# Will this change to a Trainium2 kernel pass its check?

The kernel runs 3 model parts in a row (loftr, citri, dsdec) on the 8 cores of one Trainium2 chip. It is written with Tile and Bass and kept as a source tree under src/, which a build step joins into one file. The check builds it, runs it in the instruction-level simulator with the race detector on, and compares the outputs with a reference. The source before the change passes.

## The change

~~~diff
--- a/src/common/exchange.py
+++ b/src/common/exchange.py
@@ -13,8 +13,8 @@
     links.wait_inc(links.sems[sem], inc, acquire=[out])
 def gather(k, sem, out, mine, last=False):
     _broadcast(k, sem, out, mine, last, repeat="R p f -> S p R f")
-def scatter(k, sem, out, mine, last=False):
-    _broadcast(k, sem, out, mine, last, rearrange="R p S f -> S p R f")
+def scatter(k, sem, out, mine, pattern="R p S f -> S p R f", last=False):
+    _broadcast(k, sem, out, mine, last, rearrange=pattern)
 def arms(k):
     for arm in k.tc.SwitchCoreId([POOL]):
         rank = arm.logical % CORES
--- a/src/common/stream.py
+++ b/src/common/stream.py
@@ -1,4 +1,4 @@
-RING = 8
+RING = 4
 class Stream:
     def __init__(self, k):
         self.k, self.next = k, 0
@@ -15,6 +15,9 @@
                 engine.dma_start(out=out, in_=source).then_inc(sem, 16)
                 count[sem.name] = count.get(sem.name, 0) + 16
                 done.setdefault((sem, count[sem.name]), []).append(k[slot][:])
+    def pause(self, landing):
+        sync = self.k.nc.sync
+        sync.keepalive_nop([sync.lower_ap(self.k[landing][:])])
     def group(self, name, engine, loads):
         k, done = self.k, {}
         sem = k.tc.alloc_semaphore(name)
--- a/src/common/vectors.py
+++ b/src/common/vectors.py
@@ -5,16 +5,17 @@
 LATE = {"citri_g_a0": 8, "citri_b_a0": 8, "citri_b_up0": 16, "citri_b_down0": 8, "citri_b_sq0": 1, "dsdec_g_a": 16,
         "dsdec_g_m": 16, "spare": 1}
 ROWS = EARLY | LATE
-FIRST, COUNT = sum(EARLY.values()), sum(ROWS.values())
+FIRST, SECOND = sum(EARLY.values()), sum(LATE.values())
 TAPS = 11 * 8
 BIAS = [("loftr_b_k", 0), ("loftr_b_v", 0), ("loftr_b_o", 0), ("loftr_b_mdown", 0), ("citri_b_down0", 0),
         ("citri_b_down0", 512), ("citri_b_ex0", 0), ("citri_b_ex0", 512)]
 def slots():
     return [
         Slot("vec_rows", (128, 128), BF16, "const", 2816, "load", "keys"),
+        Slot("vec_rows2", (128, 128), BF16, "const", 6592, "load", "query"),
         Slot("tap_rows", (128, 128), BF16, "const", 3072, "load", "taps"),
         Slot("vecs", (128, FIRST), F32, "const", 3328, "load", "end"),
-        Slot("vecs2", (128, COUNT - FIRST), F32, "const", 3456, "load", "end"),
+        Slot("vecs2", (128, SECOND), F32, "const", 3456, "load", "end"),
         Slot("taps", (128, TAPS), F32, "const", 3776, "load", "mlp"),
         Slot("bias", (8, 512), BF16, "const", 4160, "load", "end"),
     ]
@@ -30,21 +31,21 @@
     r = BIAS.index((name, 512 * i))
     loaded = 4 if r < 4 else 8
     return k.nc.tensor.matmul(out, k["pick"][0:loaded, r, 0:rows], k["bias"][0:loaded, cols], start=True, stop=False)
-def rows(k, names):
-    out = []
+def rows(k, slot, names):
+    out, at = [], 0
     for name in names:
-        at = sum(list(ROWS.values())[:list(ROWS).index(name)])
         source = k.ins["citri_b_sq0" if name == "spare" else name][:].rearrange("(r c) -> r c", c=128)
-        out.append(("vec_rows", k["vec_rows"][at:at + ROWS[name], :], source))
+        out.append((slot, k[slot][at:at + ROWS[name], :], source))
+        at += ROWS[name]
     return out
 def bias_rows(k, which):
     return [("bias", k["bias"][r:r + 1, :], k.ins[BIAS[r][0]][BIAS[r][1]:BIAS[r][1] + 512].rearrange("(r c) -> r c", r=1))
             for r in which]
 def taps(k):
     return [("tap_rows", k["tap_rows"][0:TAPS, :], k.ins["citri_taps0"][:, :].rearrange("j (c e) -> (j c) e", e=128))]
-def turn(k, s, rows, source, out, first, bank, *ready):
+def turn(k, s, rows, source, out, bank, *ready):
     nc, turned = k.nc, k.bank16(bank)
     wait(nc.tensor, *ready)
     wait(nc.vector, s.pe(nc.tensor.transpose(turned[:, 0:rows], k[source][0:rows, :], k["ident"][0:rows, 0:rows])))
-    return s.dve(nc.vector.tensor_copy(k[out][:, :], turned[:, first:rows]))
+    return s.dve(nc.vector.tensor_copy(k[out][:, :], turned[:, 0:rows]))
 
--- a/src/dsdec/absorb.py
+++ b/src/dsdec/absorb.py
@@ -1,13 +1,13 @@
 from src.common.sync import wait
 from src.common.names import ALU
-from src.dsdec.config import LATC, NOPE, OWN_HEADS, PAD, PARTS, QUERY, ROT, SEQS, TOKENS
-from src.dsdec.project import OUT, TURN
+from src.dsdec.config import KV, LATC, NOPE, OWN_HEADS, PAD, PARTS, QUERY, ROT, SEQS, TOKENS
+from src.dsdec.project import FRESH, OUT, TURN
 from src.dsdec.rotate import rotate
-TURNED, LATENT, ROTATED = TURN[0], (6, 1), 2
+TURNED, LATENT, ROTATED = TURN[0], (6, 3), 2
 def fill(k, s, *names):
     for name in names:
         s.pool(k.nc.gpsimd.memset(k[name][:, :, TOKENS:PAD] if name == "hT1" else k[name][:], 0.0))
-def run(k, s, query, root):
+def run(k, s, query, root, fresh):
     nc, v, a, factor = k.nc, k.nc.vector, k.nc.scalar, k["small"][:, 3:4]
     q = k.bank(OUT)[:, 0:QUERY]
     wait(v, query, root)
@@ -17,6 +17,8 @@
     m = s.pe(nc.tensor.transpose(ps, k["qn"][:, :], k["ident"][:, :]))
     wait(a, m)
     m = s.act(a.copy(k["qnT"][:, :, :].rearrange("p h t -> p (h t)"), ps))
+    wait(v, fresh)
+    s.dve(v.tensor_scalar(k["kvs"][:, :], k.bank(FRESH)[0:TOKENS, 0:KV], k["small"][0:TOKENS, 3:4], None, ALU.mult))
     turned = rotate(k, s, q[:, NOPE:].rearrange("p (h e) -> p h e", e=32), 128, factor, k["qc"], k["qs"], k["qr"])
     wait(nc.tensor, m)
     msg = k["msg_q"][:, :, :].rearrange("p s (h c j) -> p s h c j", h=OWN_HEADS, c=PARTS)
--- a/src/dsdec/config.py
+++ b/src/dsdec/config.py
@@ -5,6 +5,7 @@
 QUERY = NOPE + ROT
 LAT, LATC = 512, 4
 PAST, PASTC = 512, 4
+KV = (512 + ROT) // 8
 PARTS = LATC + 1
 ROWS = SEQS * HEADS
 SLICE, PART = WIDTH // 8, 128
--- a/src/dsdec/fresh.py
+++ b/src/dsdec/fresh.py
@@ -1,40 +1,26 @@
-from concourse import bass
 from src.common import norms
 from src.common.names import ACT, ALU
 from src.common.sync import wait
-from src.dsdec.config import CHUNKS, EPS, LAT, LATC, ROT, SEQS, TOKENS
+from src.dsdec.config import EPS, LAT, LATC, ROT, SEQS
 from src.dsdec.rotate import rotate
-DOWN, ANGLE, PICK, TURN = 0, 1, 3, 4
-def run(k, s):
+TURN = 1
+def normed(k, s):
     nc, v, small = k.nc, k.nc.vector, k["small"]
-    m = s.dve(v.tensor_copy(k["hown"][:, :, :], k["hT1"][:, :, bass.ds(k.rank * SEQS, SEQS)]))
-    pick = k.bank(PICK)[0:SEQS, 0:1]
-    wait(v, s.pe(nc.tensor.matmul(pick, k["mine"][:, :], small[0:TOKENS, 3:4], start=True, stop=True)))
-    own = s.dve(v.tensor_copy(small[0:SEQS, 4:5], pick))
-    down, angle = k.bank(DOWN)[0:SEQS, :], k.bank(ANGLE)[0:SEQS, 0:ROT]
-    wait(nc.tensor, m)
-    for c in range(CHUNKS):
-        w = k[f"w_kv{c // 8}"][:, c % 8, :]
-        nc.tensor.matmul(down, k["hown"][:, c, :], w[:, 0:LAT], start=c == 0, stop=c == CHUNKS - 1)
-        m = nc.tensor.matmul(angle, k["hown"][:, c, :], w[:, LAT:], start=c == 0, stop=c == CHUNKS - 1)
-    m = s.pe(m)
-    wait(nc.scalar, m, own)
-    sq = s.act(nc.scalar.activation(k["junk"][0:SEQS, 0:LAT], down, ACT.Square, scale=small[0:SEQS, 4:5],
-                                    accum_out=small[0:SEQS, 5:6]))
-    wait(v, m, own)
-    turned = rotate(k, s, angle.rearrange("p (h e) -> p h e", e=32), SEQS, small[0:SEQS, 4:5], k["kc"], k["ks"], k["rotn"])
+    down = k["land_k"][:, :, :].rearrange("j r c -> j (r c)")
+    sq = s.act(nc.scalar.activation(k["junk"][0:SEQS, 0:LAT], down[:, 0:LAT], ACT.Square, accum_out=small[0:SEQS, 5:6]))
+    angle = down[:, LAT:].rearrange("p (h e) -> p h e", e=32)
+    turned = rotate(k, s, angle, SEQS, 1.0, k["kc"], k["ks"], k["rotn"])
     wait(v, sq)
     m = s.dve(v.tensor_scalar(small[0:SEQS, 6:7], small[0:SEQS, 5:6], 1.0 / LAT, EPS, ALU.mult, ALU.add))
     wait(v, norms.root(k, s, small[0:SEQS, 7:8], small[0:SEQS, 6:7], k["half"][0:SEQS, :], m))
-    m = s.dve(v.tensor_tensor(small[0:SEQS, 8:9], small[0:SEQS, 7:8], small[0:SEQS, 4:5], ALU.mult))
-    wait(v, m)
-    m = s.dve(v.scalar_tensor_tensor(k["new"][:, :], down, small[0:SEQS, 8:9], k["g_c"][:, :], ALU.mult, ALU.mult))
-    ps = k.bank16(TURN)
-    wait(nc.tensor, m, turned)
+    return s.dve(v.scalar_tensor_tensor(k["new"][:, :], down[:, 0:LAT], small[0:SEQS, 7:8], k["g_c"][:, :], ALU.mult, ALU.mult)), turned
+def turned(k, s, new, rotated):
+    nc, v, ps = k.nc, k.nc.vector, k.bank16(TURN)
+    wait(nc.tensor, new, rotated)
     for c in range(LATC):
         nc.tensor.transpose(ps[:, 8 * c:8 * c + SEQS], k["new"][:, 128 * c:128 * c + 128], k["ident"][0:SEQS, 0:SEQS])
     wait(v, s.pe(nc.tensor.transpose(ps[0:ROT, 32:32 + SEQS], k["rotn"][:, :, :].rearrange("p h e -> p (h e)"),
                                      k["ident"][0:SEQS, 0:SEQS])))
     s.dve(v.tensor_copy(k["newT"][:, :, :], ps[:, 0:32].rearrange("p (c j) -> p c j", j=8)[:, :, 0:SEQS]))
-    s.dve(v.tensor_copy(k["rotnT"][:, :], ps[0:ROT, 32:32 + SEQS]))
+    return s.dve(v.tensor_copy(k["rotnT"][:, :], ps[0:ROT, 32:32 + SEQS]))
 
--- a/src/dsdec/load.py
+++ b/src/dsdec/load.py
@@ -7,13 +7,16 @@
     rot = k.ins["dsdec_rot_past"][:, :, :].rearrange("b (s p) c -> b p s c", p=128)
     out = [("rot", k["rot"][:, b, :, :], rot[b]) for b in range(SEQS)]
     return [(f"lat{b}", k[f"lat{b}"][:, :, :], lat[b]) for b in range(SEQS)] + out
+def by_heads(k, slot):
+    return [(slot, k[slot][:, :, :, :], k.ins["dsdec_" + slot][:, :, :].rearrange("(c p) h e -> p c h e", p=128))]
+def whole(k, slot, name):
+    return [(slot, k[slot][:, :, :], k.ins[name][:, :].rearrange("(c p) n -> p c n", p=128))]
 def early(k):
-    out = [("w_uk", k["w_uk"][:, :, :, :], k.ins["dsdec_w_uk"][:, :, :].rearrange("(c p) h e -> p c h e", p=128))]
-    return out + halves(k, "w_qd", "dsdec_w_q") + halves(k, "w_kv", "dsdec_w_kv") + halves(k, "w_gate", "dsdec_w_gate")
+    return by_heads(k, "w_uk") + whole(k, "w_kv", "dsdec_w_kv") + halves(k, "w_qd", "dsdec_w_q")
+def middle(k):
+    return by_heads(k, "w_uv") + halves(k, "w_gate", "dsdec_w_gate")
 def late(k):
-    out = [("w_uv", k["w_uv"][:, :, :, :], k.ins["dsdec_w_uv"][:, :, :].rearrange("(c p) h e -> p c h e", p=128))]
-    out.append(("w_od", k["w_od"][:, :, :], k.ins["dsdec_w_o"][:, :].rearrange("(c p) n -> p c n", p=128)))
-    return out + halves(k, "w_upd", "dsdec_w_up")
+    return whole(k, "w_od", "dsdec_w_o") + halves(k, "w_upd", "dsdec_w_up")
 def last(k):
     down, at, out = k.ins["dsdec_w_down"][:, :].rearrange("(r x) n -> x r n", r=8), 0, []
     for m, size in enumerate(PIECES):
--- a/src/dsdec/plan.py
+++ b/src/dsdec/plan.py
@@ -1,22 +1,22 @@
 from src.common.arena import Slot
 from src.common.names import BF16, F32
-from src.dsdec.config import (CHUNKS, HID, LATC, OWN_HEADS, PAD, PART, PARTS, PASTC, QUERY, ROWS, SEQS, SLICE, TOKENS)
+from src.dsdec.config import (CHUNKS, HID, KV, LATC, OWN_HEADS, PAD, PART, PARTS, PASTC, QUERY, ROWS, SEQS, SLICE, TOKENS)
 def weights():
     half = CHUNKS // 2
     lat = [Slot(f"lat{b}", (128, PASTC, 512), BF16, "latn", 4096 * b, "load", "context") for b in range(SEQS)]
     pairs = [Slot(f"{n}{i}", (128, half, cols), BF16, region, at + 2 * half * cols * i, first, last)
-             for n, cols, region, at, first, last in (("w_kv", 576, "wa", 12288, "conv", "fresh"),
-                                                      ("w_qd", OWN_HEADS * QUERY, "wa", 0, "up", "project"),
+             for n, cols, region, at, first, last in (("w_qd", OWN_HEADS * QUERY, "wa", 0, "up", "project"),
                                                       ("w_gate", HID, "diag", 0, "up", "ffn_up"),
-                                                      ("w_upd", HID, "cup", 0, "down", "ffn_up")) for i in range(2)]
+                                                      ("w_upd", HID, "wa", 14592, "conv", "ffn_up")) for i in range(2)]
     return lat + pairs + [
         Slot("rot", (128, SEQS, PASTC, 64), BF16, "latn", 24576, "load", "cache"),
         Slot("latT", (128, SEQS, LATC, 512), BF16, "latt", 0, "cache", "scores"),
         Slot("rotT", (64, SEQS, 512), BF16, "latt", 24576, "cache", "scores"),
+        Slot("w_kv", (128, CHUNKS, KV), BF16, "wa", 12288, "conv", "project"),
         Slot("w_uk", (128, LATC, OWN_HEADS, 128), BF16, "wa", 30720, "conv", "uk"),
         Slot("ukT", (128, OWN_HEADS, 512), BF16, "wa", 30720, "uk_out", "absorb"),
         Slot("w_od", (128, CHUNKS, SLICE), BF16, "cup", 11264, "down", "merge"),
-        Slot("w_uv", (128, LATC, OWN_HEADS, 128), BF16, "cup", 19456, "down", "mix_d"),
+        Slot("w_uv", (128, LATC, OWN_HEADS, 128), BF16, "wa", 25856, "conv", "mix_d"),
         Slot("w_downd", (128, 8, 3, SLICE), BF16, "cdown", 0, "kept", "ffn_down"),
         Slot("turns", (128, 2, 32), BF16, "const", 5184, "load", "end"),
         Slot("g_c", (SEQS, 512), BF16, "const", 5312, "load", "end"),
@@ -26,15 +26,16 @@
     message = OWN_HEADS * PARTS * SEQS, OWN_HEADS * LATC * SEQS
     return weights() + [
         Slot("xd", (TOKENS, 1024), BF16, w, 0, "kept", "merge"),
-        Slot("hT1", (128, CHUNKS, PAD), BF16, w, 2048, "kept", "fresh"),
-        Slot("hown", (128, CHUNKS, SEQS), BF16, w, 4096, "fresh", "fresh"),
-        Slot("qn", (128, 128), BF16, w, 4320, "absorb", "absorb"),
-        Slot("qc", (128, 2, 32), F32, w, 4576, "absorb", "absorb"),
-        Slot("qs", (128, 2, 32), F32, w, 4832, "absorb", "absorb"),
-        Slot("qr", (128, 2, 32), BF16, w, 5088, "absorb", "absorb"),
-        Slot("qnT", (128, 2, PAD), BF16, w, 5216, "absorb", "absorb"),
-        Slot("msg_q", (128, 8, message[0]), BF16, w, 5472, "kept", "absorb"),
-        Slot("land_q", (128, 8, message[0]), BF16, w, 6432, "kept", "scores"),
+        Slot("hT1", (128, CHUNKS, PAD), BF16, w, 2048, "kept", "project"),
+        Slot("kvs", (TOKENS, KV), F32, w, 4096, "absorb", "absorb"),
+        Slot("land_k", (SEQS, 8, KV), F32, c, 28672, "kept", "fresh"),
+        Slot("qn", (128, 128), BF16, w, 4384, "absorb", "absorb"),
+        Slot("qc", (128, 2, 32), F32, w, 4640, "absorb", "absorb"),
+        Slot("qs", (128, 2, 32), F32, w, 4896, "absorb", "absorb"),
+        Slot("qr", (128, 2, 32), BF16, w, 5152, "absorb", "absorb"),
+        Slot("qnT", (128, 2, PAD), BF16, w, 7616, "absorb", "absorb"),
+        Slot("msg_q", (128, 8, message[0]), BF16, w, 5504, "kept", "absorb"),
+        Slot("land_q", (128, 8, message[0]), BF16, w, 6496, "kept", "scores"),
         Slot("q32", (128, PARTS, SEQS, 32), BF16, w, 25600, "kept", "scores"),
         Slot("p32", (128, PASTC, SEQS, 32), BF16, w, 27520, "kept", "context"),
         Slot("land_x", (128, 8, PART), BF16, c, 21504, "kept", "ffn_up"),
--- a/src/dsdec/project.py
+++ b/src/dsdec/project.py
@@ -2,8 +2,8 @@
 from src.common.names import ACT, ALU
 from src.common.sync import wait
 from src.common.vectors import of
-from src.dsdec.config import CHUNKS, EPS, PAD, QUERY, TOKENS
-TURN, OUT, FOLD = (5, 6), 7, 0
+from src.dsdec.config import CHUNKS, EPS, KV, PAD, QUERY, TOKENS
+TURN, OUT, FOLD, FRESH = (5, 6), 7, 0, 1
 ORDER = [c + d for c in (0, 4) for d in (0, 1, 2, 3, 8, 9, 10, 11)]
 def factor(k, s, halves):
     nc, small = k.nc, k["small"]
@@ -38,9 +38,14 @@
     for n, c in enumerate(ORDER):
         if n % 8 == 0:
             wait(nc.tensor, turned[n // 8])
+        if n == 12:
+            root = fold(k, s, squares)
         for h in range(2):
             w = k[f"w_qd{c // 8}"][:, c % 8, QUERY * h:QUERY * h + QUERY]
             m = nc.tensor.matmul(out[PAD * h:PAD * h + PAD, 0:QUERY], k["hT1"][:, c, :], w, start=n == 0, stop=n == CHUNKS - 1,
                                  skip_group_check=True)
-    return s.pe(m), fold(k, s, squares)
+    query = s.pe(m)
+    for c in range(CHUNKS):
+        m = nc.tensor.matmul(k.bank(FRESH)[0:PAD, 0:KV], k["hT1"][:, c, :], k["w_kv"][:, c, :], start=c == 0, stop=c == CHUNKS - 1)
+    return query, root, s.pe(m)
 
--- a/src/dsdec/run.py
+++ b/src/dsdec/run.py
@@ -15,27 +15,34 @@
         absorb.fill(k, s, *names)
 def query(k):
     with Section(k, "dsdec_query",
-                 pe="pick bias land_hsum w_down0 w_down1 w_down2 w_down3 w_sq mean16 squeezed w_ex xd ident hT1 w_qd0 w_qd1 "
+                 pe="pick bias land_hsum w_down0 w_down1 w_down2 w_down3 w_sq mean16 squeezed w_ex xd ident hT1 w_qd0 w_qd1 w_kv "
                     "fold small qn ukT qnT qr b0 b1 b2 b3 b4 b5 b6 b7",
                  act="vecs2 squeezed sig xd squares small qnT msg_q primed half b1 b3 b4 b5 b6",
-                 dve="mean vecs2 mean16 y48 ls y48ls sig x48 xd hT1 small qn turns qc qs qr msg_q b0 b1 b2 b5 b6 b7",
+                 dve="mean vecs2 mean16 y48 ls y48ls sig x48 xd hT1 small qn kvs turns qc qs qr msg_q b0 b1 b2 b3 b5 b6 b7",
                  pool="small half") as s:
         scaled = finish.scaled(k, s)
-        halves = finish.kept(k, s, scaled, pool.run(k, s))
+        gates = pool.run(k, s)
+        for half in range(2):
+            s.early(("pe", s.count["pe"]), f"w_down{2 * half} w_down{2 * half + 1}")
+        halves = finish.kept(k, s, scaled, gates)
         absorb.run(k, s, *project.run(k, s, halves))
         warm.prime(k, s, ACT.Exp)
-def new_token(k):
-    with Section(k, "dsdec_fresh", pe="hown w_kv0 w_kv1 mine small new rotn ident b0 b1 b3 b4",
-                 act="junk small b0", pool="small half",
-                 dve="hT1 hown small turns kc ks rotn g_c new newT rotnT xd xs b0 b1 b3 b4") as s:
-        fresh.run(k, s)
+def wait_for_queries(k):
+    lists = cache.touched(range(11, 15))
+    with Section(k, "dsdec_wait", pe=lists["pe"], act=lists["act"], dve=lists["dve"] + " xd xs") as s:
+        cache.pieces(k, s, range(11, 15))
         merge.residual(k, s)
 def attend(k):
-    with Section(k, "dsdec_attend", pe=f"q32 qd latT rotT newT rotnT p spread spreadT new p32 ctx ident {LATS} b0 b2 b3 b4 b5 b6",
-                 act="land_q q32 p small spreadT primed half b2 b5", pool="land_q qd",
-                 dve="land_q q32 small dots owner spread p32 ctx msg_c b0 b2 b3 b4 b6") as s:
+    with Section(k, "dsdec_attend",
+                 pe=f"q32 qd latT rotT new newT rotn rotnT p spread spreadT p32 ctx ident {LATS} b0 b1 b2 b3 b4 b5 b6",
+                 act="land_q land_k junk q32 p small spreadT primed half b2 b5", pool="land_q qd small half",
+                 dve="land_q land_k q32 small turns kc ks rotn g_c new newT rotnT dots owner spread p32 ctx msg_c "
+                     "b0 b1 b2 b3 b4 b6") as s:
         ready, dense = scores.operands(k, s)
-        context.run(k, s, *scores.softmax(k, s, *scores.products(k, s, ready, dense)))
+        new = fresh.normed(k, s)
+        past = scores.past(k, s, ready)
+        new = scores.new(k, s, dense, fresh.turned(k, s, *new))
+        context.run(k, s, *scores.softmax(k, s, past, new))
         warm.prime(k, s, ACT.Silu)
 def values(k):
     with Section(k, "dsdec_values", pe="ident land_c w_uv b1 b7", dve="mixTd b1") as s:
--- a/src/dsdec/scores.py
+++ b/src/dsdec/scores.py
@@ -13,8 +13,8 @@
     odd = s.act(nc.scalar.copy(q32[:, 1, :, :, 16:32], halves[:, 1]))
     dense = s.pool(nc.gpsimd.tensor_copy(k["qd"][:, :, :].rearrange("p c (j x) -> p c j x", x=16), land.rearrange("p x c j -> p c j x")))
     return (even, odd), dense
-def products(k, s, ready, dense):
-    nc, out, new = k.nc, k.bank(PAST)[0:ROWS, :], k.bank(NEW)[0:ROWS, 0:SEQS]
+def past(k, s, ready):
+    nc, out = k.nc, k.bank(PAST)[0:ROWS, :]
     for t in range(2):
         wait(nc.tensor, ready[t])
         for c in range(PARTS):
@@ -23,12 +23,14 @@
                 cache = k["rotT"][:, j, :] if c == LATC else k["latT"][:, j, c, :]
                 m = nc.tensor.matmul(out[32 * g:32 * g + 32, :], part(k, "q32", c)[:, j, :], cache, start=t + c == 0,
                                      stop=t == 1 and c == PARTS - 1, skip_group_check=True)
-    past = s.pe(m)
-    wait(nc.tensor, dense)
+    return s.pe(m)
+def new(k, s, *ready):
+    nc, new = k.nc, k.bank(NEW)[0:ROWS, 0:SEQS]
+    wait(nc.tensor, *ready)
     for c in range(PARTS):
         m = nc.tensor.matmul(new, part(k, "qd", c), k["rotnT"][:, :] if c == LATC else k["newT"][:, c, :], start=c == 0,
                              stop=c == PARTS - 1)
-    return past, s.pe(m)
+    return s.pe(m)
 def softmax(k, s, past, new):
     v, a, small = k.nc.vector, k.nc.scalar, k["small"]
     out = k.bank(PAST)[0:ROWS, :]
--- a/src/loftr/run.py
+++ b/src/loftr/run.py
@@ -8,19 +8,20 @@
     with Section(k, "loftr_front",
                  pe="vec_rows tap_rows xna xnb hT ident pick bias w_k w_v ka kb vxa vxb b0 b1 b2 b3 b4 b5 b6 b7",
                  act="primed half hT vecs kma kea kmb keb vxa part b1 b4",
-                 dve="xa xb stats statsb stat_a stat_b xna xnb vecs vecs2 taps hT kma kmb kea keb ka kb vxb part b0 b2 b3 b5 b6 b7",
+                 dve="xa xb stats statsb stat_a stat_b xna xnb vecs hT kma kmb kea keb ka kb vxb part b0 b2 b3 b5 b7",
                  pool="stat_a stat_b half") as s:
         warm.prime(k, s, ACT.Exp)
-        early = vectors.turn(k, s, vectors.FIRST, "vec_rows", "vecs", 0, 7)
+        early = vectors.turn(k, s, vectors.FIRST, "vec_rows", "vecs", 7)
         warm.spin(k, 8, bank=6)
         ready = norm_in.run(k, s, early)
         keys.biases(k)
-        s.early(vectors.turn(k, s, vectors.TAPS, "tap_rows", "taps", 0, 6), "taps")
-        vectors.turn(k, s, vectors.COUNT, "vec_rows", "vecs2", vectors.FIRST, 7, early)
+        s.early(vectors.turn(k, s, vectors.TAPS, "tap_rows", "taps", 7, early), "taps")
         keys.run(k, s, ready)
 def queries(k):
-    with Section(k, "loftr_query", pe="hT w_q b2 b3", act="qm qe primed half", dve="vecs b_q1 qm qe qT b2 b3") as s:
+    with Section(k, "loftr_query", pe="hT w_q vec_rows2 ident b2 b3 b5", act="qm qe primed half",
+                 dve="vecs b_q1 qm qe qT vecs2 b2 b3 b5") as s:
         query.run(k, s)
+        vectors.turn(k, s, vectors.SECOND, "vec_rows2", "vecs2", 5)
         warm.prime(k, s, ACT.Gelu_apprx_tanh)
 def middle(k):
     with Section(k, "loftr_middle",
--- a/src/main.py
+++ b/src/main.py
@@ -4,6 +4,7 @@
 def input_shard_spec():
     return {
         "dsdec_w_q": (None, ALL),
+        "dsdec_w_kv": (None, ALL),
         "dsdec_lat_past": (ALL, None, None),
         "dsdec_rot_past": (ALL, None, None),
         "dsdec_w_uk": (None, ALL, None),
--- a/src/schedule.py
+++ b/src/schedule.py
@@ -23,14 +23,11 @@
     own, side = loftr_load.rows(k)
     k.stream.group("rows_own", nc.sync, own)
     k.stream.group("rows_side", nc.sync, side)
-    k.stream.group("vectors_early", nc.scalar, vectors.rows(k, vectors.EARLY) + vectors.bias_rows(k, range(4)))
+    k.stream.group("vectors_early", nc.scalar, vectors.rows(k, "vec_rows", vectors.EARLY) + vectors.bias_rows(k, range(4)))
     k.stream.group("taps", nc.scalar, vectors.taps(k))
-    k.stream.group("vectors_late", nc.scalar, vectors.rows(k, vectors.LATE) + vectors.bias_rows(k, range(4, 8)))
-    lat = dsdec_load.cache(k)
-    k.stream.run("stream_loftr", loftr_load.weights(k, "w_k", "w_v", "w_q") + lat[0:3] + loftr_load.weights(k, "w_o") + lat[3:4])
+    k.stream.run("stream_loftr", loftr_load.weights(k, "w_k", "w_v", "w_q") + dsdec_load.cache(k)[0:4])
+    k.stream.group("vectors_late", nc.sync, vectors.rows(k, "vec_rows2", vectors.LATE) + vectors.bias_rows(k, range(4, 8)))
     k.stream.group("tables", nc.sync, consts.rest(k, table) + dsdec_load.constants(k))
-    k.stream.run("stream_loftr2", loftr_load.weights(k, "w_mup") + lat[4:6] + loftr_load.weights(k, "w_mdown"))
-    k.stream.run("stream_citri", citri_load.weights(k) + lat[6:])
     loftr_load.fills(k)
 def stacked(nc, name, rows, cols):
     return nc.dram_tensor(name, [8, rows, cols], BF16)
@@ -44,8 +41,8 @@
         landings = [k["land_state"][:], k["land_hsum"][:], k["x48"][:], k["y48"][:], k.rows0[:], k.tail0[:]]
         with open_links(k, landings, 5) as k.links:
             first_layers(k)
-        landings = [k[n][:] for n in ("land_q", "land_c", "land_m", "land_x", "land_h", "land_y")] + [k.rows1[:]]
-        with open_links(k, landings, 7) as k.links:
+        landings = [k[n][:] for n in ("land_q", "land_k", "land_c", "land_m", "land_x", "land_h", "land_y")] + [k.rows1[:]]
+        with open_links(k, landings, 8) as k.links:
             last_layer(k)
 def first_layers(k):
     loads(k)
@@ -53,6 +50,9 @@
     taps.by_pool(k, 2)
     gather(k, 0, k["land_state"][:, :, :], k["part"][:, :])
     taps.by_pool(k, 3)
+    k.stream.pause("land_state")
+    k.stream.run("stream_loftr2", loftr_load.weights(k, "w_o", "w_mup") + dsdec_load.cache(k)[4:] + loftr_load.weights(k, "w_mdown"))
+    k.stream.run("stream_citri", citri_load.weights(k))
     loftr.queries(k)
     dsdec.turn_cache(k, "cache_a", range(0, 7))
     loftr.middle(k)
@@ -60,37 +60,44 @@
     for odd in range(2):
         k.nc.sync.dma_start(out=k["y0p"][64 * odd:64 * odd + 64, :], in_=k["y0a"][odd::2, :])
     rows_from_first(k, 1, k["x48"][:, :], k["y0p"][64:112, :])
-    k.stream.run("stream_dsdec", dsdec_load.early(k))
+    k.stream.run("stream_query", citri_load.scale(k) + dsdec_load.early(k))
     citri.hidden(k)
     gather(k, 3, k["land_hsum"][:, :, :], k["hsum"][:, :])
-    k.stream.run("stream_late", citri_load.scale(k) + dsdec_load.late(k))
+    dsdec.fill(k, "hT1", "msg_q", "q32", "p32")
     rows_from_first(k, 4, k["y48"][:, :], k["yb"][64:112, :], last=True)
+    k.stream.pause("y48")
+    k.stream.run("stream_middle", dsdec_load.middle(k))
 def last_layer(k):
-    dsdec.fill(k, "hT1", "msg_q", "q32", "p32")
-    dsdec.turn_cache(k, "cache_b", range(11, 15))
     dsdec.turn_uk(k)
     dsdec.query(k)
     scatter(k, 0, k["land_q"][:, :, :], k["msg_q"][:, :, :])
+    scatter(k, 7, k["land_k"][:, :, :], k["kvs"][:, :], "R (S j) f -> S j R f")
     dsdec.fill(k, "xs", "mixTd", "hidTd")
-    k.stream.run("stream_last", dsdec_load.last(k))
-    store(k, k.outs[0][0:1024, :], k.rows0[:, :, :].rearrange("r p f -> (r p) f"))
-    store(k, k.outs[0][1024:1280, :], k.tail0[:, :, :].rearrange("r p f -> (r p) f"))
-    dsdec.new_token(k)
+    dsdec.wait_for_queries(k)
+    k.stream.pause("land_q")
+    k.stream.run("stream_late", dsdec_load.late(k))
     dsdec.attend(k)
     scatter(k, 1, k["land_c"][:, :, :], k["msg_c"][:, :, :])
     citri.own_rows(k)
     rows_to_first(k, 6, [(k.rows1, k["y1"][:, :])])
     dsdec.values(k)
     gather(k, 2, k["land_m"][:, :, :], k["mixTd"][:, :, :].rearrange("p h t -> p (h t)"))
+    k.stream.pause("land_m")
+    k.stream.run("stream_last", dsdec_load.last(k))
     dsdec.out(k)
     gather(k, 3, k["land_x"][:, :, :], k["x2s16"][:, :])
-    for odd in range(2):
-        store(k, k.outs[1][:, :].rearrange("(r i t) f -> t r i f", r=8, t=2)[odd], k.rows1[:, 64 * odd:64 * odd + 64, :])
+    k.stream.pause("land_x")
+    store(k, k.outs[0][0:1024, :], k.rows0[:, :, :].rearrange("r p f -> (r p) f"))
+    store(k, k.outs[0][1024:1280, :], k.tail0[:, :, :].rearrange("r p f -> (r p) f"))
+    even = k.outs[1][:, :].rearrange("(r i t) f -> t r i f", r=8, t=2)
+    store(k, even[0], k.rows1[:, 0:64, :])
     dsdec.ffn_up(k)
     gather(k, 4, k["land_h"][:, :, :], k["hidTd"][:, :, :].rearrange("p m t -> p (m t)"))
+    k.stream.pause("land_h")
+    store(k, even[1], k.rows1[:, 64:128, :])
     dsdec.ffn_down(k)
     gather(k, 5, k["land_y"][:, :, :], k["ys"][:, :], last=True)
     out = k.outs[2][:, :].rearrange("t (r h c) -> h t r c", r=8, h=2)
-    for half in range(2):
-        k.nc.sync.dma_start(out=out[half], in_=k["land_y"][64 * half:64 * half + 48, :, :])
+    for half, engine in enumerate((k.nc.sync, k.nc.scalar)):
+        engine.dma_start(out=out[half], in_=k["land_y"][64 * half:64 * half + 48, :, :])
 
~~~

## Review

The diff alters the stream ring, tile placements, the links and the order of sections. How does src/common/arena.py turn a Slot's region, offset and first and last names into memory and lifetime?

~~~text
$ cat -n src/common/arena.py | sed -n '1,61p'
1	from dataclasses import dataclass
2	from concourse import mybir
3	from src.common.names import F32, KB
4	REGIONS = {
5	    "const": 7 * KB + 512,
6	    "work": 32 * KB,
7	    "wa": 32 * KB,
8	    "latn": 27 * KB,
9	    "latt": 30 * KB,
10	    "cup": 32 * KB,
11	    "cdown": 32 * KB,
12	    "gate": 4 * KB,
13	    "diag": 11 * KB,
14	}
15	BANKS = 8
16	@dataclass(frozen=True)
17	class Slot:
18	    name: str
19	    shape: tuple
20	    dtype: object
21	    region: str
22	    at: int
23	    first: str
24	    last: str
25	    @property
26	    def nbytes(self):
27	        n = 4 if self.dtype == F32 else 2
28	        for d in self.shape[1:]:
29	            n *= d
30	        return -(-n // 32) * 32
31	def starts():
32	    out, at = {}, 0
33	    for name, size in REGIONS.items():
34	        out[name] = at
35	        at += size
36	    return out, at
37	def check(slots, order):
38	    base, total = starts()
39	    when = {name: i for i, name in enumerate(order)}
40	    spans = []
41	    for s in slots:
42	        assert s.at % 32 == 0 and s.at + s.nbytes <= REGIONS[s.region], f"{s.name} leaves region {s.region}"
43	        lo = base[s.region] + s.at
44	        spans.append((lo, lo + s.nbytes, when[s.first], when[s.last], s.name))
45	    for i, a in enumerate(spans):
46	        for b in spans[:i]:
47	            clash = a[0] < b[1] and b[0] < a[1] and a[2] <= b[3] and b[2] <= a[3]
48	            assert not clash, f"{a[4]} and {b[4]} share bytes while both are live"
49	    return base, total
50	class Memory:
51	    def __init__(self, nc, slots, order):
52	        base, total = check(slots, order)
53	        low = -(-nc._sbuf_addr_for_side("left") // 32) * 32
54	        nc.alloc_sbuf_tensor("arena", [128, total], mybir.dt.uint8)
55	        self.slots = {s.name: s for s in slots}
56	        assert len(self.slots) == len(slots), "two slots have one name"
57	        self.tensors = {s.name: nc.alloc_sbuf_tensor_at(s.name, list(s.shape), s.dtype, offset=low + base[s.region] + s.at)
58	                        for s in slots}
59	        self.banks = [nc.alloc_psum_tensor(f"bank{i}", [128, 512], F32) for i in range(BANKS)]
60	    def __getitem__(self, name):
61	        return self.tensors[name]
~~~

How does src/schedule.py order the loads, sections and links before the change?

~~~text
$ cat -n src/schedule.py | sed -n '1,80p'
1	from src.citri import load as citri_load
2	from src.citri import plan as citri_plan
3	from src.citri import run as citri
4	from src.citri import taps
5	from src.common import consts, vectors
6	from src.common.exchange import gather, open_links, rows_from_first, rows_to_first, scatter
7	from src.common.names import BF16
8	from src.common.stream import Stream
9	from src.dsdec import load as dsdec_load
10	from src.dsdec import plan as dsdec_plan
11	from src.dsdec import run as dsdec
12	from src.loftr import load as loftr_load
13	from src.loftr import plan as loftr_plan
14	from src.loftr import run as loftr
15	ORDER = ["load", "norm_in", "keys", "cache", "query", "taps", "state", "mix", "attn_out", "mlp", "handover", "conv", "uk", "uk_out",
16	         "up", "down", "pool", "kept", "project", "absorb", "fresh", "scores", "context", "citri_out", "y1_out", "mix_d", "merge",
17	         "ffn_up", "ffn_down", "end"]
18	def slots():
19	    return consts.slots() + vectors.slots() + loftr_plan.slots() + citri_plan.slots() + dsdec_plan.slots()
20	def loads(k):
21	    nc, table = k.nc, consts.tables(k.nc)
22	    consts.load_cast(k, table)
23	    own, side = loftr_load.rows(k)
24	    k.stream.group("rows_own", nc.sync, own)
25	    k.stream.group("rows_side", nc.sync, side)
26	    k.stream.group("vectors_early", nc.scalar, vectors.rows(k, vectors.EARLY) + vectors.bias_rows(k, range(4)))
27	    k.stream.group("taps", nc.scalar, vectors.taps(k))
28	    k.stream.group("vectors_late", nc.scalar, vectors.rows(k, vectors.LATE) + vectors.bias_rows(k, range(4, 8)))
29	    lat = dsdec_load.cache(k)
30	    k.stream.run("stream_loftr", loftr_load.weights(k, "w_k", "w_v", "w_q") + lat[0:3] + loftr_load.weights(k, "w_o") + lat[3:4])
31	    k.stream.group("tables", nc.sync, consts.rest(k, table) + dsdec_load.constants(k))
32	    k.stream.run("stream_loftr2", loftr_load.weights(k, "w_mup") + lat[4:6] + loftr_load.weights(k, "w_mdown"))
33	    k.stream.run("stream_citri", citri_load.weights(k) + lat[6:])
34	    loftr_load.fills(k)
35	def stacked(nc, name, rows, cols):
36	    return nc.dram_tensor(name, [8, rows, cols], BF16)
37	def store(k, out, landing):
38	    k.nc.sync.dma_start(out=out, in_=landing, cond=k.rank < 1)
39	def run(k):
40	    with k.tc.manual_schedule():
41	        k.stream = Stream(k)
42	        k.rows0, k.tail0 = stacked(k.nc, "y0_rows", 128, 512), stacked(k.nc, "y0_tail", 32, 512)
43	        k.rows1 = stacked(k.nc, "y1_rows", 128, 1024)
44	        landings = [k["land_state"][:], k["land_hsum"][:], k["x48"][:], k["y48"][:], k.rows0[:], k.tail0[:]]
45	        with open_links(k, landings, 5) as k.links:
46	            first_layers(k)
47	        landings = [k[n][:] for n in ("land_q", "land_c", "land_m", "land_x", "land_h", "land_y")] + [k.rows1[:]]
48	        with open_links(k, landings, 7) as k.links:
49	            last_layer(k)
50	def first_layers(k):
51	    loads(k)
52	    loftr.front(k)
53	    taps.by_pool(k, 2)
54	    gather(k, 0, k["land_state"][:, :, :], k["part"][:, :])
55	    taps.by_pool(k, 3)
56	    loftr.queries(k)
57	    dsdec.turn_cache(k, "cache_a", range(0, 7))
58	    loftr.middle(k)
59	    rows_to_first(k, 2, [(k.rows0, k["y0a"][:, :]), (k.tail0, k["y0b"][0:32, :])])
60	    for odd in range(2):
61	        k.nc.sync.dma_start(out=k["y0p"][64 * odd:64 * odd + 64, :], in_=k["y0a"][odd::2, :])
62	    rows_from_first(k, 1, k["x48"][:, :], k["y0p"][64:112, :])
63	    k.stream.run("stream_dsdec", dsdec_load.early(k))
64	    citri.hidden(k)
65	    gather(k, 3, k["land_hsum"][:, :, :], k["hsum"][:, :])
66	    k.stream.run("stream_late", citri_load.scale(k) + dsdec_load.late(k))
67	    rows_from_first(k, 4, k["y48"][:, :], k["yb"][64:112, :], last=True)
68	def last_layer(k):
69	    dsdec.fill(k, "hT1", "msg_q", "q32", "p32")
70	    dsdec.turn_cache(k, "cache_b", range(11, 15))
71	    dsdec.turn_uk(k)
72	    dsdec.query(k)
73	    scatter(k, 0, k["land_q"][:, :, :], k["msg_q"][:, :, :])
74	    dsdec.fill(k, "xs", "mixTd", "hidTd")
75	    k.stream.run("stream_last", dsdec_load.last(k))
76	    store(k, k.outs[0][0:1024, :], k.rows0[:, :, :].rearrange("r p f -> (r p) f"))
77	    store(k, k.outs[0][1024:1280, :], k.tail0[:, :, :].rearrange("r p f -> (r p) f"))
78	    dsdec.new_token(k)
79	    dsdec.attend(k)
80	    scatter(k, 1, k["land_c"][:, :, :], k["msg_c"][:, :, :])
~~~

The change lowers RING to 4 and adds pause. How do the ring of semaphores, the queues and the releases work in src/common/stream.py?

~~~text
$ cat -n src/common/stream.py | sed -n '1,24p'
1	RING = 8
2	class Stream:
3	    def __init__(self, k):
4	        self.k, self.next = k, 0
5	        self.ring = [k.tc.alloc_semaphore(f"stream_{i}") for i in range(RING)]
6	    def run(self, name, loads):
7	        k, engine = self.k, self.k.nc.sync
8	        done, count = {}, {}
9	        with k.tc.tile_critical(name=name, done=done):
10	            for slot, out, source in loads:
11	                sem = self.ring[self.next % RING]
12	                self.next += 1
13	                if sem.name in count:
14	                    engine.wait_ge(sem, count[sem.name])
15	                engine.dma_start(out=out, in_=source).then_inc(sem, 16)
16	                count[sem.name] = count.get(sem.name, 0) + 16
17	                done.setdefault((sem, count[sem.name]), []).append(k[slot][:])
18	    def group(self, name, engine, loads):
19	        k, done = self.k, {}
20	        sem = k.tc.alloc_semaphore(name)
21	        with k.tc.tile_critical(name=name, done=done):
22	            for _, out, source in loads:
23	                engine.dma_start(out=out, in_=source).then_inc(sem, 16)
24	            done[sem, 16 * len(loads)] = [k[slot][:] for slot in dict.fromkeys(load[0] for load in loads)]
~~~

arena.py refuses overlap by the ORDER labels; Stream publishes releases through done marks; Stream.run waits on the ring only within one run. What are the slots, offsets and lifetimes of the dsdec tiles before the change in src/dsdec/plan.py?

~~~text
$ cat -n src/dsdec/plan.py | sed -n '1,69p'
1	from src.common.arena import Slot
2	from src.common.names import BF16, F32
3	from src.dsdec.config import (CHUNKS, HID, LATC, OWN_HEADS, PAD, PART, PARTS, PASTC, QUERY, ROWS, SEQS, SLICE, TOKENS)
4	def weights():
5	    half = CHUNKS // 2
6	    lat = [Slot(f"lat{b}", (128, PASTC, 512), BF16, "latn", 4096 * b, "load", "context") for b in range(SEQS)]
7	    pairs = [Slot(f"{n}{i}", (128, half, cols), BF16, region, at + 2 * half * cols * i, first, last)
8	             for n, cols, region, at, first, last in (("w_kv", 576, "wa", 12288, "conv", "fresh"),
9	                                                      ("w_qd", OWN_HEADS * QUERY, "wa", 0, "up", "project"),
10	                                                      ("w_gate", HID, "diag", 0, "up", "ffn_up"),
11	                                                      ("w_upd", HID, "cup", 0, "down", "ffn_up")) for i in range(2)]
12	    return lat + pairs + [
13	        Slot("rot", (128, SEQS, PASTC, 64), BF16, "latn", 24576, "load", "cache"),
14	        Slot("latT", (128, SEQS, LATC, 512), BF16, "latt", 0, "cache", "scores"),
15	        Slot("rotT", (64, SEQS, 512), BF16, "latt", 24576, "cache", "scores"),
16	        Slot("w_uk", (128, LATC, OWN_HEADS, 128), BF16, "wa", 30720, "conv", "uk"),
17	        Slot("ukT", (128, OWN_HEADS, 512), BF16, "wa", 30720, "uk_out", "absorb"),
18	        Slot("w_od", (128, CHUNKS, SLICE), BF16, "cup", 11264, "down", "merge"),
19	        Slot("w_uv", (128, LATC, OWN_HEADS, 128), BF16, "cup", 19456, "down", "mix_d"),
20	        Slot("w_downd", (128, 8, 3, SLICE), BF16, "cdown", 0, "kept", "ffn_down"),
21	        Slot("turns", (128, 2, 32), BF16, "const", 5184, "load", "end"),
22	        Slot("g_c", (SEQS, 512), BF16, "const", 5312, "load", "end"),
23	    ]
24	def slots():
25	    w, c, d = "work", "cup", "cdown"
26	    message = OWN_HEADS * PARTS * SEQS, OWN_HEADS * LATC * SEQS
27	    return weights() + [
28	        Slot("xd", (TOKENS, 1024), BF16, w, 0, "kept", "merge"),
29	        Slot("hT1", (128, CHUNKS, PAD), BF16, w, 2048, "kept", "fresh"),
30	        Slot("hown", (128, CHUNKS, SEQS), BF16, w, 4096, "fresh", "fresh"),
31	        Slot("qn", (128, 128), BF16, w, 4320, "absorb", "absorb"),
32	        Slot("qc", (128, 2, 32), F32, w, 4576, "absorb", "absorb"),
33	        Slot("qs", (128, 2, 32), F32, w, 4832, "absorb", "absorb"),
34	        Slot("qr", (128, 2, 32), BF16, w, 5088, "absorb", "absorb"),
35	        Slot("qnT", (128, 2, PAD), BF16, w, 5216, "absorb", "absorb"),
36	        Slot("msg_q", (128, 8, message[0]), BF16, w, 5472, "kept", "absorb"),
37	        Slot("land_q", (128, 8, message[0]), BF16, w, 6432, "kept", "scores"),
38	        Slot("q32", (128, PARTS, SEQS, 32), BF16, w, 25600, "kept", "scores"),
39	        Slot("p32", (128, PASTC, SEQS, 32), BF16, w, 27520, "kept", "context"),
40	        Slot("land_x", (128, 8, PART), BF16, c, 21504, "kept", "ffn_up"),
41	        Slot("land_h", (128, 8, 3 * PAD), BF16, c, 23552, "kept", "ffn_down"),
42	        Slot("land_y", (128, 8, PART), BF16, c, 26624, "kept", "end"),
43	        Slot("land_m", (128, 8, OWN_HEADS * PAD), BF16, d, 12288, "kept", "merge"),
44	        Slot("x2s", (128, PART), F32, d, 14336, "merge", "ffn_down"),
45	        Slot("x2s16", (128, PART), BF16, d, 14848, "merge", "merge"),
46	        Slot("xs", (128, PART), BF16, d, 15104, "kept", "merge"),
47	        Slot("h2Td", (128, CHUNKS, PAD), BF16, d, 15360, "ffn_up", "ffn_up"),
48	        Slot("gated", (128, HID), F32, d, 17408, "ffn_up", "ffn_up"),
49	        Slot("hidd", (PAD, HID), BF16, d, 18816, "ffn_up", "ffn_up"),
50	        Slot("hidTd", (128, 3, PAD), BF16, d, 19520, "kept", "ffn_up"),
51	        Slot("ys", (128, PART), BF16, d, 19904, "ffn_down", "end"),
52	        Slot("new", (SEQS, 512), BF16, d, 20160, "fresh", "context"),
53	        Slot("newT", (128, LATC, SEQS), BF16, d, 21184, "fresh", "scores"),
54	        Slot("rotn", (SEQS, 2, 32), BF16, d, 21248, "fresh", "fresh"),
55	        Slot("rotnT", (64, SEQS), BF16, d, 21376, "fresh", "scores"),
56	        Slot("kc", (SEQS, 2, 32), F32, d, 21408, "fresh", "fresh"),
57	        Slot("ks", (SEQS, 2, 32), F32, d, 21664, "fresh", "fresh"),
58	        Slot("junk", (128, 1024), BF16, d, 21920, "fresh", "ffn_up"),
59	        Slot("dots", (ROWS, SEQS), F32, d, 23968, "scores", "scores"),
60	        Slot("spread", (ROWS, SEQS), BF16, d, 24000, "scores", "context"),
61	        Slot("spreadT", (SEQS, ROWS), BF16, d, 24032, "context", "context"),
62	        Slot("p", (ROWS, 512), BF16, d, 24224, "scores", "context"),
63	        Slot("ctx", (ROWS, 512), BF16, d, 25248, "context", "context"),
64	        Slot("msg_c", (128, 8, message[1]), BF16, d, 26272, "context", "context"),
65	        Slot("land_c", (128, 8, message[1]), BF16, d, 27040, "kept", "mix_d"),
66	        Slot("mixTd", (128, OWN_HEADS, PAD), BF16, d, 27808, "kept", "mix_d"),
67	        Slot("qd", (128, PARTS, ROWS), BF16, d, 28064, "scores", "scores"),
68	        Slot("squares", (TOKENS, 1024), BF16, w, 20992, "project", "project"),
69	    ]
~~~

dsdec/plan.py put w_upd0 and w_upd1 in cup and w_kv in wa up to fresh; the change moves w_upd, w_uv and qnT, and adds kvs, land_k and vec_rows2. Which tiles of src/citri/plan.py lie in those regions, and until which label?

~~~text
$ grep -rnE 'Slot\(|region|"(wa|cup|work|const|diag|latt|cdown)", [0-9]|HID|(w|c|d|wa|wb) = ' src/citri/plan.py
1:from src.citri.config import CHUNKS, HALF, HIDDEN, KEPT, TAPS
5:    w, c = "work", "const"
7:    out = [Slot(f"w_up{i}", (128, CHUNKS, 512), BF16, "cup", 8192 * i, "load", "up") for i in range(4)]
8:    out += [Slot(f"w_down{i}", (128, 4, 1024), BF16, "cdown", 8192 * i, "load", "pool") for i in range(4)]
10:        Slot("xT_lo", halves, BF16, w, 15712, "handover", "conv"),
11:        Slot("xT_hi", halves, BF16, w, 16288, "handover", "conv"),
12:        Slot("diag_a", (128, 2, TAPS, 256), BF16, "wa", 0, "taps", "conv"),
13:        Slot("diag_b", (128, 2, TAPS, 256), BF16, "diag", 0, "taps", "conv"),
14:        Slot("un", (128, CHUNKS, 128), BF16, w, 0, "conv", "conv"),
15:        Slot("cstats", (128, 12), F32, w, 23040, "conv", "conv"),
16:        Slot("cstat", (128, 3), F32, w, 23104, "conv", "conv"),
17:        Slot("hTc", (128, CHUNKS, 128), BF16, w, 2048, "conv", "up"),
18:        Slot("hidc", (128, HIDDEN, 128), BF16, w, 4096, "up", "down"),
19:        Slot("hsum", (128, HIDDEN), BF16, c, 7360, "up", "up"),
20:        Slot("hsum32", (128, HIDDEN), F32, c, 7456, "up", "up"),
21:        Slot("land_hsum", (128, 8, HIDDEN), BF16, c, 6336, "load", "pool"),
22:        Slot("mean", (128, CHUNKS), F32, c, 7424, "pool", "pool"),
23:        Slot("yb", (128, 1024), BF16, w, 8192, "down", "citri_out"),
24:        Slot("y1", (128, 1024), BF16, w, 10240, "citri_out", "y1_out"),
25:        Slot("squeezed", (128, 128), BF16, w, 12288, "pool", "pool"),
26:        Slot("mean16", (128, CHUNKS), BF16, w, 12544, "pool", "pool"),
27:        Slot("y0p", (128, 512), BF16, w, 12576, "conv", "citri_out"),
28:        Slot("ls", (128, 1024), BF16, w, 16896, "down", "citri_out"),
29:        Slot("sig", (128, 1024), BF16, w, 18944, "pool", "citri_out"),
30:        Slot("yls", (128, 1024), BF16, w, 20992, "citri_out", "citri_out"),
31:        Slot("y48ls", (KEPT, 1024), BF16, w, 23552, "kept", "kept"),
32:        Slot("x48", (KEPT, 512), BF16, w, 29696, "load", "kept"),
33:        Slot("y48", (KEPT, 1024), BF16, w, 30720, "load", "kept"),
34:        Slot("w_sq", (128, CHUNKS, 128), BF16, "gate", 0, "load", "pool"),
35:        Slot("w_ex", (128, 1024), BF16, "gate", 2048, "load", "pool"),
~~~

Which loftr tiles of src/loftr/plan.py lie in wa, work and cup, and which labels end them?

~~~text
$ cat -n src/loftr/plan.py | sed -n '1,49p'
1	from src.common.arena import Slot
2	from src.common.names import BF16, F32
3	from src.loftr.config import CHUNKS, HEADS, HIDDEN, LAND, TOKENS
4	def slots():
5	    w = "work"
6	    return [
7	        Slot("xa", (128, 512), BF16, w, 0, "load", "attn_out"),
8	        Slot("xb", (128, 512), BF16, w, 1024, "load", "attn_out"),
9	        Slot("xna", (128, 512), BF16, w, 2048, "norm_in", "norm_in"),
10	        Slot("xnb", (128, 512), BF16, w, 3072, "norm_in", "norm_in"),
11	        Slot("hT", (128, CHUNKS, TOKENS), BF16, w, 4096, "norm_in", "query"),
12	        Slot("qT", (128, CHUNKS, TOKENS), BF16, w, 5472, "query", "mix"),
13	        Slot("part", (128, LAND), BF16, w, 6848, "keys", "state"),
14	        Slot("land_state", (128, 8, LAND), BF16, w, 7392, "load", "state"),
15	        Slot("sx", (128, CHUNKS, 130), BF16, w, 11552, "load", "mix"),
16	        Slot("vxa", (128, HEADS, 65), BF16, w, 13600, "load", "keys"),
17	        Slot("vxb", (128, HEADS, 65), BF16, w, 14656, "load", "keys"),
18	        Slot("ka", (128, 512), BF16, w, 15712, "keys", "keys"),
19	        Slot("kb", (128, 512), BF16, w, 16736, "keys", "keys"),
20	        Slot("mixT", (128, CHUNKS, TOKENS), BF16, w, 17760, "mix", "attn_out"),
21	        Slot("x2a", (128, 512), F32, w, 19136, "attn_out", "mlp"),
22	        Slot("x2b", (128, 512), F32, w, 21184, "attn_out", "mlp"),
23	        Slot("kma", (128, 512), F32, w, 23232, "keys", "keys"),
24	        Slot("kea", (128, 512), BF16, w, 25280, "keys", "keys"),
25	        Slot("kmb", (128, 512), F32, w, 26304, "keys", "keys"),
26	        Slot("keb", (128, 512), BF16, w, 28352, "keys", "keys"),
27	        Slot("qm", (128, CHUNKS, TOKENS), F32, w, 23232, "query", "query"),
28	        Slot("qe", (128, CHUNKS, TOKENS), BF16, w, 25984, "query", "query"),
29	        Slot("mixa", (128, 512), BF16, w, 23232, "mix", "mix"),
30	        Slot("mixb", (128, 512), BF16, w, 24256, "mix", "mix"),
31	        Slot("inv", (128, 2, HEADS), F32, w, 25280, "mix", "mix"),
32	        Slot("b_q1", (128, 4), F32, w, 29376, "load", "query"),
33	        Slot("stats", (128, 12), F32, w, 29440, "norm_in", "mlp"),
34	        Slot("stat_a", (128, 2), F32, w, 29504, "norm_in", "mlp"),
35	        Slot("stat_b", (128, 2), F32, w, 29536, "norm_in", "mlp"),
36	        Slot("statsb", (128, 12), F32, w, 29568, "norm_in", "mlp"),
37	        Slot("x2na", (128, 512), BF16, w, 2048, "attn_out", "attn_out"),
38	        Slot("x2nb", (128, 512), BF16, w, 3072, "attn_out", "attn_out"),
39	        Slot("h2T", (128, CHUNKS, TOKENS), BF16, w, 4096, "attn_out", "mlp"),
40	        Slot("hidT", (128, HIDDEN, TOKENS), BF16, w, 5472, "mlp", "mlp"),
41	        Slot("y0a", (128, 512), BF16, w, 13600, "mlp", "citri_out"),
42	        Slot("y0b", (128, 512), BF16, w, 14656, "mlp", "handover"),
43	        Slot("w_q", (128, 4, 512), BF16, "wa", 0, "load", "query"),
44	        Slot("w_k", (128, 4, 512), BF16, "wa", 4096, "load", "keys"),
45	        Slot("w_v", (128, 4, 512), BF16, "wa", 8192, "load", "keys"),
46	        Slot("w_o", (128, 4, 512), BF16, "wa", 12288, "load", "attn_out"),
47	        Slot("w_mup", (128, 4, 1024), BF16, "wa", 16384, "load", "mlp"),
48	        Slot("w_mdown", (128, 8, 512), BF16, "wa", 24576, "load", "mlp"),
49	    ]
~~~

The bytes near 6592 of const are not in the dsdec plan, whose const tiles turns and g_c start at 5184 and 5312. Which const tiles does src/common/consts.py place at 5312 and above?

~~~text
$ cat -n src/common/consts.py | sed -n '1,43p'
1	import numpy as np
2	from concourse import bass
3	from src.common.arena import Slot
4	from src.common.names import BF16, CORES, F32
5	FIRST, LAST = "load", "end"
6	ROWS = 8
7	def slots():
8	    c = "const"
9	    return [
10	        Slot("ident", (128, 128), BF16, c, 0, FIRST, LAST),
11	        Slot("pairs", (128, 128), BF16, c, 256, FIRST, LAST),
12	        Slot("pick", (ROWS, ROWS, 128), BF16, c, 512, FIRST, LAST),
13	        Slot("edges", (128, 2), F32, c, 2592, FIRST, LAST),
14	        Slot("mine", (48, 6), F32, c, 2624, FIRST, LAST),
15	        Slot("owner", (96, 6), F32, c, 2656, FIRST, LAST),
16	        Slot("half", (128, 1), F32, c, 2688, FIRST, LAST),
17	        Slot("fold", (128, 128), F32, c, 6848, FIRST, LAST),
18	        Slot("small", (128, 16), F32, c, 7520, FIRST, LAST),
19	        Slot("primed", (128, 1), F32, c, 7584, FIRST, LAST),
20	    ]
21	def tables(nc):
22	    edges = np.ones((CORES, 2), np.float32)
23	    edges[0, 0] = edges[CORES - 1, 1] = 0.0
24	    mine = np.zeros((CORES * 48, 6), np.float32)
25	    for r in range(CORES):
26	        for j in range(6):
27	            mine[48 * r + 6 * r + j, j] = 1.0
28	    owner = np.repeat(np.eye(6, dtype=np.float32), 16, axis=0)
29	    pairs = np.kron(np.eye(2, dtype=np.float32), np.ones((64, 64), np.float32))
30	    pick = np.repeat(np.eye(ROWS, dtype=np.float32)[:, :, None], 128, axis=2)
31	    tokens = np.diag((np.arange(64) < 48).astype(np.float32))
32	    fold = np.kron(np.ones((2, 2), np.float32), tokens)
33	    arrays = dict(edges=edges, mine=mine, owner=owner, pairs=pairs, pick=pick, fold=fold, ident=np.eye(128, dtype=np.float32))
34	    return {name: nc.inline_tensor(a, name=f"table_{name}") for name, a in arrays.items()}
35	def load_cast(k, table):
36	    for name in ("ident", "pick", "pairs"):
37	        k.nc.gpsimd.dma_start(out=k[name][:], in_=table[name][:])
38	    k.nc.vector.memset(k["half"][:, :], -0.5)
39	def rest(k, table):
40	    rank = k.rank
41	    return [("edges", k["edges"][:, :], table["edges"][bass.ds(rank, 1), :].to_broadcast([128, 2])),
42	            ("mine", k["mine"][:, :], table["mine"][bass.ds(rank * 48, 48), :]),
43	            ("owner", k["owner"][:, :], table["owner"][:, :]), ("fold", k["fold"][:, :], table["fold"][:, :])]
~~~

With HIDDEN at 16, land_hsum ends at 6592 and fold starts at 6848, so vec_rows2 fits at 6592 in const; the wa tiles of loftr end by mlp. Which names does src/dsdec/run.py list before the change?

~~~text
$ cat -n src/dsdec/run.py | sed -n '1,57p'
1	from src.citri import finish, pool
2	from src.common import warm
3	from src.common.names import ACT
4	from src.common.sync import Section
5	from src.dsdec import absorb, cache, context, ffn, fresh, merge, project, scores
6	LATS = " ".join(f"lat{b}" for b in range(6))
7	def turn_cache(k, name, numbers, engines=("act", "dve")):
8	    with Section(k, name, **cache.touched(numbers, engines)) as s:
9	        cache.pieces(k, s, numbers, engines)
10	def turn_uk(k):
11	    with Section(k, "dsdec_uk", pe="w_uk ident b6 b7", act="ukT b7", dve="ukT b6") as s:
12	        cache.keys_up(k, s)
13	def fill(k, *names):
14	    with Section(k, "fill_" + names[0], pool=" ".join(names)) as s:
15	        absorb.fill(k, s, *names)
16	def query(k):
17	    with Section(k, "dsdec_query",
18	                 pe="pick bias land_hsum w_down0 w_down1 w_down2 w_down3 w_sq mean16 squeezed w_ex xd ident hT1 w_qd0 w_qd1 "
19	                    "fold small qn ukT qnT qr b0 b1 b2 b3 b4 b5 b6 b7",
20	                 act="vecs2 squeezed sig xd squares small qnT msg_q primed half b1 b3 b4 b5 b6",
21	                 dve="mean vecs2 mean16 y48 ls y48ls sig x48 xd hT1 small qn turns qc qs qr msg_q b0 b1 b2 b5 b6 b7",
22	                 pool="small half") as s:
23	        scaled = finish.scaled(k, s)
24	        halves = finish.kept(k, s, scaled, pool.run(k, s))
25	        absorb.run(k, s, *project.run(k, s, halves))
26	        warm.prime(k, s, ACT.Exp)
27	def new_token(k):
28	    with Section(k, "dsdec_fresh", pe="hown w_kv0 w_kv1 mine small new rotn ident b0 b1 b3 b4",
29	                 act="junk small b0", pool="small half",
30	                 dve="hT1 hown small turns kc ks rotn g_c new newT rotnT xd xs b0 b1 b3 b4") as s:
31	        fresh.run(k, s)
32	        merge.residual(k, s)
33	def attend(k):
34	    with Section(k, "dsdec_attend", pe=f"q32 qd latT rotT newT rotnT p spread spreadT new p32 ctx ident {LATS} b0 b2 b3 b4 b5 b6",
35	                 act="land_q q32 p small spreadT primed half b2 b5", pool="land_q qd",
36	                 dve="land_q q32 small dots owner spread p32 ctx msg_c b0 b2 b3 b4 b6") as s:
37	        ready, dense = scores.operands(k, s)
38	        context.run(k, s, *scores.softmax(k, s, *scores.products(k, s, ready, dense)))
39	        warm.prime(k, s, ACT.Silu)
40	def values(k):
41	    with Section(k, "dsdec_values", pe="ident land_c w_uv b1 b7", dve="mixTd b1") as s:
42	        warm.spin(k, 11)
43	        merge.values(k, s)
44	def out(k):
45	    with Section(k, "dsdec_out", pe="ident land_m w_od b2 b7", dve="xs x2s x2s16 b2") as s:
46	        warm.spin(k, 11)
47	        s.early(merge.project(k, s), "x2s16")
48	def ffn_up(k):
49	    with Section(k, "dsdec_up", pe="ident land_x h2Td w_gate0 w_gate1 w_upd0 w_upd1 fold small hidd b2 b3 b4 b5 b6 b7",
50	                 act="land_x junk small gated b5", pool="small half",
51	                 dve="vecs2 h2Td small gated hidd hidTd b2 b3 b4 b5 b6") as s:
52	        warm.spin(k, 11)
53	        ffn.up(k, s)
54	def ffn_down(k):
55	    with Section(k, "dsdec_down", pe="ident land_h w_downd b1 b7", dve="ys x2s b1") as s:
56	        warm.spin(k, 11)
57	        ffn.down(k, s)
~~~

FRESH takes bank 1 and fold runs early at n equal to 12. What order do turned, squares, fold and the matmuls have in src/dsdec/project.py?

~~~text
$ cat -n src/dsdec/project.py | sed -n '1,45p'
1	from src.common import norms
2	from src.common.names import ACT, ALU
3	from src.common.sync import wait
4	from src.common.vectors import of
5	from src.dsdec.config import CHUNKS, EPS, PAD, QUERY, TOKENS
6	TURN, OUT, FOLD = (5, 6), 7, 0
7	ORDER = [c + d for c in (0, 4) for d in (0, 1, 2, 3, 8, 9, 10, 11)]
8	def factor(k, s, halves):
9	    nc, small = k.nc, k["small"]
10	    for half, ready in enumerate(halves):
11	        cols = slice(512 * half, 512 * half + 512)
12	        wait(nc.scalar, ready)
13	        m = s.act(nc.scalar.activation(k["squares"][:, cols], k["xd"][:, cols], ACT.Square, accum_out=small[0:TOKENS, half:half + 1]))
14	    return m
15	def fold(k, s, ready):
16	    nc, small, out = k.nc, k["small"], k.bank(FOLD)[:, 0:1]
17	    wait(nc.tensor, ready)
18	    nc.tensor.matmul(out, k["fold"][0:TOKENS, :], small[0:TOKENS, 0:1], start=True, stop=False)
19	    wait(nc.vector, s.pe(nc.tensor.matmul(out, k["fold"][0:TOKENS, :], small[0:TOKENS, 1:2], start=False, stop=True)))
20	    m = s.dve(nc.vector.tensor_scalar(small[:, 2:3], out, 1.0 / 1024, EPS, ALU.mult, ALU.add))
21	    return norms.root(k, s, small[:, 3:4], small[:, 2:3], k["half"][:, :], m)
22	def run(k, s, halves):
23	    nc, v, turned = k.nc, k.nc.vector, []
24	    squares = factor(k, s, halves)
25	    for half, bank in enumerate(TURN):
26	        ps = k.bank16(bank)[:, 0:4 * PAD].rearrange("p (c t) -> p c t", c=4)[:, :, 0:TOKENS]
27	        wait(nc.tensor, halves[half])
28	        for q in range(4):
29	            m = nc.tensor.transpose(ps[:, q, :], k["xd"][:, 512 * half + 128 * q:512 * half + 128 * q + 128],
30	                                    k["ident"][0:TOKENS, 0:TOKENS])
31	        wait(v, s.pe(m))
32	        for copy in (0, 8):
33	            c = copy + 4 * half
34	            gain = of(k, "dsdec_g_a", c, 4).unsqueeze(2).to_broadcast([128, 4, TOKENS])
35	            m = s.dve(v.tensor_tensor(k["hT1"][:, c:c + 4, 0:TOKENS], ps, gain, ALU.mult))
36	        turned.append(m)
37	    out = k.bank(OUT)
38	    for n, c in enumerate(ORDER):
39	        if n % 8 == 0:
40	            wait(nc.tensor, turned[n // 8])
41	        for h in range(2):
42	            w = k[f"w_qd{c // 8}"][:, c % 8, QUERY * h:QUERY * h + QUERY]
43	            m = nc.tensor.matmul(out[PAD * h:PAD * h + PAD, 0:QUERY], k["hT1"][:, c, :], w, start=n == 0, stop=n == CHUNKS - 1,
44	                                 skip_group_check=True)
45	    return s.pe(m), fold(k, s, squares)
~~~

LATENT moves from bank 1 to bank 3 and kvs reads bank 1. Which engine writes and reads the LATENT banks in src/dsdec/absorb.py, and what stands ahead of each?

~~~text
$ cat -n src/dsdec/absorb.py | sed -n '1,38p'
1	from src.common.sync import wait
2	from src.common.names import ALU
3	from src.dsdec.config import LATC, NOPE, OWN_HEADS, PAD, PARTS, QUERY, ROT, SEQS, TOKENS
4	from src.dsdec.project import OUT, TURN
5	from src.dsdec.rotate import rotate
6	TURNED, LATENT, ROTATED = TURN[0], (6, 1), 2
7	def fill(k, s, *names):
8	    for name in names:
9	        s.pool(k.nc.gpsimd.memset(k[name][:, :, TOKENS:PAD] if name == "hT1" else k[name][:], 0.0))
10	def run(k, s, query, root):
11	    nc, v, a, factor = k.nc, k.nc.vector, k.nc.scalar, k["small"][:, 3:4]
12	    q = k.bank(OUT)[:, 0:QUERY]
13	    wait(v, query, root)
14	    m = s.dve(v.tensor_scalar(k["qn"][:, :], q[:, 0:NOPE], factor, None, ALU.mult))
15	    ps = k.bank16(TURNED)[:, 0:128]
16	    wait(nc.tensor, m)
17	    m = s.pe(nc.tensor.transpose(ps, k["qn"][:, :], k["ident"][:, :]))
18	    wait(a, m)
19	    m = s.act(a.copy(k["qnT"][:, :, :].rearrange("p h t -> p (h t)"), ps))
20	    turned = rotate(k, s, q[:, NOPE:].rearrange("p (h e) -> p h e", e=32), 128, factor, k["qc"], k["qs"], k["qr"])
21	    wait(nc.tensor, m)
22	    msg = k["msg_q"][:, :, :].rearrange("p s (h c j) -> p s h c j", h=OWN_HEADS, c=PARTS)
23	    for h, bank in enumerate(LATENT):
24	        out = k.bank(bank)[:, 0:LATC * TOKENS].rearrange("p (c t) -> p c t", c=LATC)
25	        for c in range(LATC):
26	            m = nc.tensor.matmul(out[:, c, :], k["ukT"][:, h, 128 * c:128 * c + 128], k["qnT"][:, h, 0:TOKENS], start=True,
27	                                 stop=True)
28	        wait(a if h == 0 else v, s.pe(m))
29	        out = out.rearrange("p c (s j) -> p s c j", j=SEQS)
30	        if h == 0:
31	            s.act(a.copy(msg[:, :, h, 0:LATC, :], out))
32	        else:
33	            s.dve(v.tensor_copy(msg[:, :, h, 0:LATC, :], out))
34	    ps = k.bank16(ROTATED)[0:ROT, 0:128]
35	    wait(nc.tensor, turned)
36	    wait(v, s.pe(nc.tensor.transpose(ps, k["qr"][:, :, :].rearrange("p h e -> p (h e)"), k["ident"][:, :])))
37	    ps = ps.rearrange("p (h t) -> p h t", h=OWN_HEADS)[:, :, 0:TOKENS].rearrange("p h (s j) -> p h s j", j=SEQS)
38	    s.dve(v.tensor_copy(msg[0:ROT, :, :, LATC, :].rearrange("p s h j -> p h s j"), ps))
~~~

Which engines write and read banks 0, 1 and 3 in src/citri/pool.py, and by which marks?

~~~text
$ cat -n src/citri/pool.py | sed -n '1,32p'
1	from src.citri.config import CHUNKS, HIDDEN
2	from src.common.names import ACT, ALU, AX
3	from src.common.sync import wait
4	from src.common.vectors import add_bias, of
5	MEAN, SQUEEZE, EXCITE = 0, 1, (3, 4)
6	def run(k, s):
7	    nc = k.nc
8	    for half, bank in enumerate(EXCITE):
9	        add_bias(k, k.bank(bank), "citri_b_ex0", half)
10	    parts = k.bank(MEAN)[:, 0:8 * CHUNKS].rearrange("p (c r) -> p c r", r=8)
11	    for c in range(CHUNKS):
12	        for i in range(HIDDEN):
13	            m = nc.tensor.matmul(parts[:, c, :], k[f"w_down{i // 4}"][:, i % 4, 128 * c:128 * c + 128],
14	                                 k["land_hsum"][:, :, i], start=i == 0, stop=i == HIDDEN - 1, skip_group_check=True)
15	    wait(nc.vector, s.pe(m))
16	    m = s.dve(nc.vector.tensor_reduce(k["mean"][:, :], parts, AX.X, ALU.add))
17	    wait(nc.vector, m)
18	    m = s.dve(nc.vector.scalar_tensor_tensor(k["mean16"][:, :], k["mean"][:, :], 1.0 / 1024,
19	                                             of(k, "citri_b_down0", 0, CHUNKS), ALU.mult, ALU.add))
20	    sq = k.bank(SQUEEZE)[:, 0:1]
21	    wait(nc.tensor, m)
22	    for c in range(CHUNKS):
23	        m = nc.tensor.matmul(sq, k["w_sq"][:, c, :], k["mean16"][:, c:c + 1], start=c == 0, stop=c == CHUNKS - 1)
24	    wait(nc.scalar, s.pe(m))
25	    m = s.act(nc.scalar.activation(k["squeezed"][:, :], sq.to_broadcast([128, 128]), ACT.Relu, bias=of(k, "citri_b_sq0")))
26	    wait(nc.tensor, m)
27	    marks = []
28	    for half, bank in enumerate(EXCITE):
29	        cols = slice(512 * half, 512 * half + 512)
30	        wait(nc.scalar, s.pe(nc.tensor.matmul(k.bank(bank), k["squeezed"][:, :], k["w_ex"][:, cols], start=False, stop=True)))
31	        marks.append(s.act(nc.scalar.activation(k["sig"][:, cols], k.bank(bank), ACT.Sigmoid)))
32	    return marks
~~~

finish.kept runs between pool.run and project.run in dsdec_query. Which marks does src/citri/finish.py return?

~~~text
$ cat -n src/citri/finish.py | sed -n '1,24p'
1	from src.citri.config import KEPT
2	from src.common.names import ALU
3	from src.common.sync import wait
4	def scaled(k, s):
5	    return s.dve(k.nc.vector.tensor_tensor(k["y48ls"][:, :], k["y48"][:, :], k["ls"][0:KEPT, :], ALU.mult))
6	def kept(k, s, ready, gates):
7	    v, marks = k.nc.vector, []
8	    wait(v, ready)
9	    for half in range(2):
10	        cols = slice(512 * half, 512 * half + 512)
11	        wait(v, gates[half])
12	        m = s.dve(v.tensor_tensor(k["y48ls"][:, cols], k["y48ls"][:, cols], k["sig"][0:KEPT, cols], ALU.mult))
13	        wait(v, m)
14	        marks.append(s.dve(v.tensor_tensor(k["xd"][:, cols], k["y48ls"][:, cols], k["x48"][:, :], ALU.add)))
15	    return marks
16	def own(k, s):
17	    v = k.nc.vector
18	    m = s.dve(v.tensor_tensor(k["yls"][:, :], k["yb"][:, :], k["ls"][:, :], ALU.mult))
19	    wait(v, m)
20	    m = s.dve(v.tensor_tensor(k["yls"][:, :], k["yls"][:, :], k["sig"][:, :], ALU.mult))
21	    wait(v, m)
22	    x = k["y0p"][:, :].unsqueeze(1).to_broadcast([128, 2, 512])
23	    s.dve(v.tensor_tensor(k["y1"][:, :].rearrange("p (h c) -> p h c", h=2), k["yls"][:, :].rearrange("p (h c) -> p h c", h=2),
24	                          x, ALU.add))
~~~

project, absorb, pool and finish show that bank 3 and bank 1 readers on ACT precede the PE writes through the halves marks. The merge.py, context.py and scale lines were not shown. Offsets, banks, marks and Sync order that were read agree. Does the changed kernel pass when the check runs?

## Verdict

1. Memory. The change moves w_upd and w_uv, makes w_kv one tile at 12288, and adds land_k, kvs and vec_rows2. In wa, 12288+16*72*2=14592, then 14592+2*8*352*2=25856, then 25856+4*2*128*2=27904, below w_uk at 30720. land_k starts where land_y ends (26624+8*128*2=28672). vec_rows2 fills 6592 to 6848, before fold. land_q now overlaps land_state, whose label ended earlier.
2. Banks. FRESH on bank 1 follows the ACT reader of SQUEEZE, and LATENT on bank 3 follows the EXCITE reader, through sig, finish.kept and the halves marks.
3. Waits. kvs waits for fresh and root. fold at n=12 needs squares, which do not depend on those matmuls. newT waits for new and rotated; the new product waits for dense and the last copy.
4. Sync order. Each pause follows the gather, scatter or rows_from_first that fills its tile; the loads needed to reach each stand ahead of it. Within one run the ring waits before reuse at any RING.
5. Open: context.py banks, merge.residual's marks, the place of conv against stream_query, the scale load. The old order likely had w_qd before hidden too. The Sync queue blocking weighs most, and no cycle was found.

Forecast: passes.

## The check

~~~text
tile_stack_loftr_citri_dsdec.py: 47 modules, 1643 lines
Relative error of output 0 in the simulator: 2.714e-03
Relative error of output 1 in the simulator: 3.326e-03
Relative error of output 2 in the simulator: 4.638e-03
1 passed
~~~

## What the pass rests on

The check passed, with relative errors of 2.714e-03, 3.326e-03 and 4.638e-03, so no hazard fired. In absorb.py the read of bank 1 into kvs rests on wait(v, fresh). Are bank and bank16 one tensor or two in src/common/kernel.py?

~~~text
$ cat -n src/common/kernel.py | sed -n '1,19p'
1	from src.common import sync
2	from src.common.arena import BANKS, Memory
3	from src.common.names import BF16
4	class Kernel:
5	    def __init__(self, tc, ins, outs, slots, order):
6	        self.tc, self.nc = tc, tc.nc
7	        self.ins, self.outs = ins, outs
8	        self.mem = Memory(tc.nc, slots, order)
9	        self.lines = sync.lines(tc)
10	        self.rank = tc.nc.partition_id()
11	    def __getitem__(self, name):
12	        if len(name) == 2 and name[0] == "b" and name[1].isdigit():
13	            return self.mem.banks[int(name[1])]
14	        return self.mem[name]
15	    def bank(self, i):
16	        assert i < BANKS
17	        return self.mem.banks[i][:]
18	    def bank16(self, i):
19	        return self.mem.banks[i][:].bitcast(BF16)
~~~

The changed src/dsdec/absorb.py places wait(v, fresh) ahead of the kvs copy. Which waits stand on DVE before it?

~~~text
$ cat -n src/dsdec/absorb.py | sed -n '8,36p'
8	    for name in names:
9	        s.pool(k.nc.gpsimd.memset(k[name][:, :, TOKENS:PAD] if name == "hT1" else k[name][:], 0.0))
10	def run(k, s, query, root, fresh):
11	    nc, v, a, factor = k.nc, k.nc.vector, k.nc.scalar, k["small"][:, 3:4]
12	    q = k.bank(OUT)[:, 0:QUERY]
13	    wait(v, query, root)
14	    m = s.dve(v.tensor_scalar(k["qn"][:, :], q[:, 0:NOPE], factor, None, ALU.mult))
15	    ps = k.bank16(TURNED)[:, 0:128]
16	    wait(nc.tensor, m)
17	    m = s.pe(nc.tensor.transpose(ps, k["qn"][:, :], k["ident"][:, :]))
18	    wait(a, m)
19	    m = s.act(a.copy(k["qnT"][:, :, :].rearrange("p h t -> p (h t)"), ps))
20	    wait(v, fresh)
21	    s.dve(v.tensor_scalar(k["kvs"][:, :], k.bank(FRESH)[0:TOKENS, 0:KV], k["small"][0:TOKENS, 3:4], None, ALU.mult))
22	    turned = rotate(k, s, q[:, NOPE:].rearrange("p (h e) -> p h e", e=32), 128, factor, k["qc"], k["qs"], k["qr"])
23	    wait(nc.tensor, m)
24	    msg = k["msg_q"][:, :, :].rearrange("p s (h c j) -> p s h c j", h=OWN_HEADS, c=PARTS)
25	    for h, bank in enumerate(LATENT):
26	        out = k.bank(bank)[:, 0:LATC * TOKENS].rearrange("p (c t) -> p c t", c=LATC)
27	        for c in range(LATC):
28	            m = nc.tensor.matmul(out[:, c, :], k["ukT"][:, h, 128 * c:128 * c + 128], k["qnT"][:, h, 0:TOKENS], start=True,
29	                                 stop=True)
30	        wait(a if h == 0 else v, s.pe(m))
31	        out = out.rearrange("p c (s j) -> p s c j", j=SEQS)
32	        if h == 0:
33	            s.act(a.copy(msg[:, :, h, 0:LATC, :], out))
34	        else:
35	            s.dve(v.tensor_copy(msg[:, :, h, 0:LATC, :], out))
36	    ps = k.bank16(ROTATED)[0:ROT, 0:128]
~~~

The mark of fresh comes from the end of project.run. Do the query mark and the root mark stand ahead of the FRESH matmuls in the changed src/dsdec/project.py?

~~~text
$ cat -n src/dsdec/project.py | sed -n '36,51p'
36	        turned.append(m)
37	    out = k.bank(OUT)
38	    for n, c in enumerate(ORDER):
39	        if n % 8 == 0:
40	            wait(nc.tensor, turned[n // 8])
41	        if n == 12:
42	            root = fold(k, s, squares)
43	        for h in range(2):
44	            w = k[f"w_qd{c // 8}"][:, c % 8, QUERY * h:QUERY * h + QUERY]
45	            m = nc.tensor.matmul(out[PAD * h:PAD * h + PAD, 0:QUERY], k["hT1"][:, c, :], w, start=n == 0, stop=n == CHUNKS - 1,
46	                                 skip_group_check=True)
47	    query = s.pe(m)
48	    for c in range(CHUNKS):
49	        m = nc.tensor.matmul(k.bank(FRESH)[0:PAD, 0:KV], k["hT1"][:, c, :], k["w_kv"][:, c, :], start=c == 0, stop=c == CHUNKS - 1)
50	    return query, root, s.pe(m)
~~~

kernel.py lines 15 to 19 give one tensor per bank, bitcast for bank16, and project.py lines 47 to 50 set the query mark before the FRESH matmuls, with root taken at n equal to 12. Removing wait(v, fresh) leaves the kvs read of bank 1 behind query and root. How does the changed kernel end then?

wait(v, fresh) at line 20 of src/dsdec/absorb.py holds the DVE copy into kvs until the PE has finished the FRESH matmuls into bank 1. The DVE waits before it in src/dsdec/absorb.py, query and root, both come from marks set ahead of those matmuls in src/dsdec/project.py. Without the wait nothing orders the DVE read of bank 1 against the PE writes, so the race detector should report a data race on bank 1.

~~~diff
--- a/src/dsdec/absorb.py
+++ b/src/dsdec/absorb.py
@@ -17,7 +17,6 @@
     m = s.pe(nc.tensor.transpose(ps, k["qn"][:, :], k["ident"][:, :]))
     wait(a, m)
     m = s.act(a.copy(k["qnT"][:, :, :].rearrange("p h t -> p (h t)"), ps))
-    wait(v, fresh)
     s.dve(v.tensor_scalar(k["kvs"][:, :], k.bank(FRESH)[0:TOKENS, 0:KV], k["small"][0:TOKENS, 3:4], None, ALU.mult))
     turned = rotate(k, s, q[:, NOPE:].rearrange("p (h e) -> p h e", e=32), 128, factor, k["qc"], k["qs"], k["qr"])
     wait(nc.tensor, m)
~~~

The build should succeed and the simulator should stop with a RaceCondition between a PE matmul into bank1 at line 49 of src/dsdec/project.py and the DVE read of bank1 for kvs in src/dsdec/absorb.py.

~~~text
tile_stack_loftr_citri_dsdec.py: 47 modules, 1642 lines
E   concourse.bass_interp.WorkerRaceCondition: Worker process crashed during simulation: 1 (exit code 1), 2 (exit code 1), 3 (exit code 1), 4 (exit code 1), 5 (exit code 1), 6 (exit code 1), 7 (exit code 1), 8 (exit code 1)
E   Worker 1 raised bass_rust.PsumBankConflict: PSUM bank conflict (core 0): DVE READ(bank1) and the earlier PE WRITE(bank1) both use PSUM bank 1, partitions 0-31, and nothing orders them: the earlier instruction is PE instruction #716 and engine DVE is only synchronized with PE instructions through #700. Two engines may not access one 2048-byte PSUM bank within the same 32-partition quadrant at the same time, reads included and whether or not their bytes overlap (here partitions 0-63 on PE and 0-47 on DVE): the bank is one single-ported RAM per partition and the hardware does not arbitrate. On trn2 the NEFF runs to completion and NRT reports TRAINIUM_NC_ERROR_TYPE_PSUM_COLLISION (NRT_EXEC_COMPLETED_WITH_ERR, code 1004), a colliding read can return corrupted data and a colliding Activation or DVE write is mostly dropped; measured for every pairing of a PE write, an Activation read or write and a DVE read or write in one block, clean across quadrants and across banks. Order the two with a semaphore wait, or put them on different banks. (neuron-cc's scheduler fences such pairs, in a pa
E   Prior Instruction I-4349 :  PE Matmult out=[dt.float32@bank1_set:[[512, 64], [1, 72]]] in=[dt.bfloat16@timed_kernel/w_kv_202_set+1080:[[1152, 128], [1, 72]], dt.bfloat16@timed_kernel/hT1_211_set+960:[[1024, 128], [1, 64]]] start_tensor_calc=False stop_tensor_calc=True tile_size=(128, 64) tile_position=(0, 0)  update:S[line_pe]++1 layer=timed_kernel
E   Current Instruction I-4357 : DVE TensorScalarPtr out=[dt.float32@timed_kernel/kvs_212_set:[[72, 48], [1, 72]]] in=[dt.float32@bank1_set:[[512, 48], [1, 72]], dt.float32@timed_kernel/small_102_set+3:[[16, 48], [1, 1]]] op0=AluOpType.mult reverse0=False op1=AluOpType.bypass reverse1=False apply_transpose=False is_tensor_scalar_addr=False is_scalar_tensor_tensor=False is_tensor_tensor_scan=False negate_second_output=False  update:S[line_dve]++1 layer=timed_kernel
E   Prior WRITE AP: PhysicalAccessPattern(ap=[[512, 64], [1, 72]], offset=0, dtype=dt.float32, dynamic_ap_info=None, memref='bank1', memsetref='bank1_set', shape_register=None, bass_ap=None)
E   Current READ AP: PhysicalAccessPattern(ap=[[512, 48], [1, 72]], offset=0, dtype=dt.float32, dynamic_ap_info=None, memref='bank1', memsetref='bank1_set', shape_register=None, bass_ap=None)
E   Prior Instruction Traceback:
E     File "test_sim_stack_loftr_citri_dsdec.py", line 1161, in test_tile_stack_loftr_citri_dsdec
E       _rtest()
E     File "test_sim_stack_loftr_citri_dsdec.py", line 867, in test_tile_stack_loftr_citri_dsdec
E       _ret = tile_stack_loftr_citri_dsdec_kernel(tc, ins, outs)
E     File "src/main.py:18, in tile_stack_loftr_citri_dsdec_kernel
E       schedule__run(common_kernel__Kernel(tc, ins, outs, schedule__slots(), schedule__ORDER))
E     File "src/schedule.py:46, in schedule__run
E       schedule__last_layer(k)
E     File "src/schedule.py:72, in schedule__last_layer
E       dsdec_run__query(k)
E     File "src/dsdec/run.py:28, in dsdec_run__query
E       dsdec_absorb__run(k, s, *dsdec_project__run(k, s, halves))
E     File "src/dsdec/project.py:49, in dsdec_project__run
E       m = nc.tensor.matmul(k.bank(dsdec_project__FRESH)[0:dsdec_config__PAD, 0:dsdec_config__KV], k["hT1"][:, c, :], k["w_kv"][:, c, :], start=c == 0, stop=c == dsdec_config__CHUNKS - 1)
E   Current Instruction Traceback:
E     File "test_sim_stack_loftr_citri_dsdec.py", line 1161, in test_tile_stack_loftr_citri_dsdec
E       _rtest()
E     File "test_sim_stack_loftr_citri_dsdec.py", line 867, in test_tile_stack_loftr_citri_dsdec
E       _ret = tile_stack_loftr_citri_dsdec_kernel(tc, ins, outs)
E     File "src/main.py:18, in tile_stack_loftr_citri_dsdec_kernel
E       schedule__run(common_kernel__Kernel(tc, ins, outs, schedule__slots(), schedule__ORDER))
E     File "src/schedule.py:46, in schedule__run
E       schedule__last_layer(k)
E     File "src/schedule.py:72, in schedule__last_layer
E       dsdec_run__query(k)
E     File "src/dsdec/run.py:28, in dsdec_run__query
E       dsdec_absorb__run(k, s, *dsdec_project__run(k, s, halves))
E     File "src/dsdec/absorb.py:20, in dsdec_absorb__run
E       s.dve(v.tensor_scalar(k["kvs"][:, :], k.bank(dsdec_project__FRESH)[0:dsdec_config__TOKENS, 0:dsdec_config__KV], k["small"][0:dsdec_config__TOKENS, 3:4], None, common_names__ALU.mult))
E   (The other workers' errors are in this exception's `raised`, and on stderr.)
1 failed
~~~

## Why

In the changed src/dsdec/project.py the query and root marks are set ahead of the FRESH matmuls, which write bank 1, and one more PE mark, passed on as fresh, follows the last of them. In src/dsdec/absorb.py `wait(v, fresh)` holds the DVE multiply from bank 1 into kvs for that mark. With the wait the check passed; without it worker 1 raised PsumBankConflict on bank 1: DVE was synchronized with PE only through #700, and the earlier write was #716. The runs do not isolate the moved tiles, the pauses or the scatter of land_k.

The DVE read of the w_kv matmul result in bank 1 held, before the change and in the version that passed, behind a PE mark set after the last of those matmuls, and failed behind marks set ahead of them.

Read before the verdict: src/common/arena.py:1-61, src/schedule.py:1-80, src/common/stream.py:1-24, src/dsdec/plan.py:1-69, src/loftr/plan.py:1-49, src/common/consts.py:1-43, src/dsdec/run.py:1-57, src/dsdec/project.py:1-45, src/dsdec/absorb.py:1-38, src/citri/pool.py:1-32, src/citri/finish.py:1-24.
